# Will this change to a Trainium2 kernel pass its check?

The kernel runs 3 model parts in a row (switch, bloom560, glmedge) on the 8 cores of one Trainium2 chip. It is written with Tile and Bass and kept as a source tree under src/, which a build step joins into one file. The check builds it, runs it in the instruction-level simulator with the race detector on, and compares the outputs with a reference. The source before the change passes.

## The change

~~~diff
--- a/src/common/exchange.py
+++ b/src/common/exchange.py
@@ -2,32 +2,38 @@
 from concourse.replica_groups import get_cc_xor_peer_info
 from src.common.arena import BF
 from src.common.kernel import CORES
-def exchange(k, parts, **pattern):
-    sent = k.nc.gpsimd.remote_dma_broadcast_local_sem_inc * len(parts)
-    with k.tc.collective(replica_groups=CORES, shared_outs=[out for out, _ in parts], sems=len(parts) + 1) as cc:
+def exchange(k, parts, then=None, moves=(), **pattern):
+    n, sent = len(parts), k.nc.gpsimd.remote_dma_broadcast_local_sem_inc * len(parts)
+    outs = [out for out, _ in parts] + [every for _, every, _ in moves]
+    with k.tc.collective(replica_groups=CORES, shared_outs=outs, sems=n + 1 + len(moves)) as cc:
         for (out, in_), sem in zip(parts, cc.sems):
-            inc = cc.remote_dma_broadcast_einops(out, in_, remote_sem=sem, local_sem=cc.sems[-1], **pattern)
+            inc = cc.remote_dma_broadcast_einops(out, in_, remote_sem=sem, local_sem=cc.sems[n], **pattern)
             cc.wait_inc(sem, inc, acquire=[out])
-        cc.wait_inc(cc.sems[-1], sent, acquire_for_writing=[in_ for _, in_ in parts], block_collective=True)
+        cc.wait_inc(cc.sems[n], sent, acquire_for_writing=[in_ for _, in_ in parts], block_collective=True)
+        if then:
+            then()
+            send_to_rank0(k, cc, moves, cc.sems[n + 1 :])
 def on_rank0(k, work):
     for arm in k.tc.SwitchCoreId([mybir.EngineType.SP], n=128):
         if arm.logical % 8 == 0:
             work()
 def to_rank0(k, moves):
-    tc = k.tc
-    with tc.collective(replica_groups=CORES, shared_outs=[every for _, every, _ in moves], sems=len(moves), stream=moves[0][0].tensor.name) as cc:
-        for arm in tc.SwitchCoreId([mybir.EngineType.Pool], n=128):
-            rank = arm.logical % 8
-            if rank:
-                peer = get_cc_xor_peer_info(arm.logical, rank, node_id_4=arm.node_id_4)
-                route = dict(pid=peer.peer_pid, routing_id=peer.peer_routing_id, dma_engine_mask=peer.peer_dma_mask)
-                for (part, _, place), sem in zip(moves, cc.sems):
-                    cc.remote_dma(place(rank), part, remote_sem=sem, **route)
-                continue
+    with k.tc.collective(replica_groups=CORES, shared_outs=[every for _, every, _ in moves], sems=len(moves), stream=moves[0][0].tensor.name) as cc:
+        send_to_rank0(k, cc, moves, cc.sems, barrier=True)
+def send_to_rank0(k, cc, moves, sems, barrier=False):
+    for arm in k.tc.SwitchCoreId([mybir.EngineType.Pool], n=128):
+        rank = arm.logical % 8
+        if rank:
+            peer = get_cc_xor_peer_info(arm.logical, rank, node_id_4=arm.node_id_4)
+            route = dict(pid=peer.peer_pid, routing_id=peer.peer_routing_id, dma_engine_mask=peer.peer_dma_mask)
+            for (part, _, place), sem in zip(moves, sems):
+                cc.remote_dma(place(rank), part, remote_sem=sem, **route)
+            continue
+        if barrier:
             cc.wait_entry_barrier(synchronizes=[])
-            masks = [get_cc_xor_peer_info(arm.logical ^ r, r, node_id_4=arm.node_id_4).peer_dma_mask for r in range(1, 8)]
-            for (_, every, _), sem in zip(moves, cc.sems):
-                cc.wait_inc(sem, sum(mask.bit_count() for mask in masks), acquire=[every])
+        masks = [get_cc_xor_peer_info(arm.logical ^ r, r, node_id_4=arm.node_id_4).peer_dma_mask for r in range(1, 8)]
+        for (_, every, _), sem in zip(moves, sems):
+            cc.wait_inc(sem, sum(mask.bit_count() for mask in masks), acquire=[every])
 class Rows:
     def __init__(self, k, tile, out):
         self.k, self.tile = k, tile
@@ -47,9 +53,9 @@
     def own(self):
         for tile, _, cols in self.tiles:
             self.k.nc.scalar.dma_start(out=self.out[0:16, cols], in_=tile[0:16, :])
-    def send(self):
+    def moves(self):
         place = lambda every: lambda rank: every[16 * rank : 16 * rank + 16, :]
-        to_rank0(self.k, [(tile[0:16, :], every[:, :], place(every)) for tile, every, _ in self.tiles])
+        return [(tile[0:16, :], every[:, :], place(every)) for tile, every, _ in self.tiles]
     def store(self):
         for _, every, cols in self.tiles:
             self.k.nc.sync.dma_start(out=self.out[16:, cols], in_=every[16:, :])
--- a/src/common/stream.py
+++ b/src/common/stream.py
@@ -1,4 +1,4 @@
-RING = 16
+RING = 8
 class Stream:
     def __init__(self, tc):
         self.queue = tc.nc.sync
--- a/src/glmedge/front.py
+++ b/src/glmedge/front.py
@@ -17,17 +17,18 @@
     one = dve(v.tensor_copy(a.y1b[:, lo:mid], a.ps[:, lo:mid]))
     finished(k, dve, "y1b")
     dve.wait(v, one)
-    first = dve(mean_square(nc, v, a.junk3[:], a.y1b[:, lo:mid], R, a.r3[:, 0:1]))
+    dve.wait(v, dve(mean_square(nc, v, a.junk3[:], a.y1b[:, lo:mid], R, a.r3[:, 0:1])))
+    first = dve(v.tensor_scalar(a.r3[:, 0:1], a.r3[:, 0:1], EPS, None, op0=ALU.add))
     beside()
-    dve.wait(v, first)
     pe.wait(s, done[1])
-    act.wait(v, act(mean_square(nc, s, a.gate3[:, 0:512], a.ps[:, mid:hi], R, a.r3[:, 1:2])))
-    total = dve(v.tensor_scalar(a.r3[:, 0:1], a.r3[:, 0:1], a.r3[:, 1:2], EPS, op0=ALU.add, op1=ALU.add))
+    squared = act(mean_square(nc, s, a.gate3[:, 0:512], a.ps[:, mid:hi], R, a.r3[:, 1:2]))
+    act.wait(v, squared)
     two = dve(v.tensor_copy(a.y1b[:, mid:hi], a.ps[:, mid:hi]))
     finished(k, dve, "y1b")
-    dve.wait(s, total)
-    act.wait(s, act(s.activation(a.r3[:, 0:1], a.r3[:, 0:1], ACTF.Ln)))
-    rstd = act(s.activation(a.r3[:, 0:1], a.r3[:, 0:1], ACTF.Exp, scale=-0.5))
+    act.wait(s, squared)
+    dve.wait(s, first)
+    act.wait(s, act(s.activation(a.r3[:, 1:2], a.r3[:, 1:2], ACTF.Ln, bias=a.r3[:, 0:1])))
+    rstd = act(s.activation(a.r3[:, 0:1], a.r3[:, 1:2], ACTF.Exp, scale=-0.5))
     dve.wait(v, two)
     return rstd
 def scale(k, rstd):
--- a/src/schedule.py
+++ b/src/schedule.py
@@ -30,9 +30,7 @@
         y1.send()
         glm.feed(k)
         on_rank0(k, lambda: (y1.own(), y1.store()))
-        exchange(k, [(a.parts3_0[:], a.part3_0[:]), (a.parts3_1[:], a.part3_1[:])], rearrange="R (S j) f -> S (R j) f", sizes=dict(j=16))
-        glm.finish(k)
-        y2.own()
-        y2.send()
+        parts = [(a.parts3_0[:], a.part3_0[:]), (a.parts3_1[:], a.part3_1[:])]
+        exchange(k, parts, lambda: (glm.finish(k), y2.own()), y2.moves(), rearrange="R (S j) f -> S (R j) f", sizes=dict(j=16))
         on_rank0(k, y2.store)
 
--- a/src/switch/outproj.py
+++ b/src/switch/outproj.py
@@ -21,10 +21,13 @@
     for i, (lo, hi) in enumerate(WIDE):
         pe.wait(s, ticks[i])
         squared = act(mean_square(nc, s, a.junk_s[:, lo:hi], a.ps[:, lo:hi], D, a.rr[:, i : i + 1]))
-    act.wait(v, squared)
-    dve.wait(s, dve(v.tensor_scalar(a.rr[:, 0:1], a.rr[:, 0:1], a.rr[:, 1:2], EPS, op0=ALU.add, op1=ALU.add)))
-    act.wait(s, act(s.activation(a.rr[:, 0:1], a.rr[:, 0:1], ACTF.Ln)))
-    rstd = act(s.activation(a.rr[:, 0:1], a.rr[:, 0:1], ACTF.Exp, scale=-0.5))
+        if i == 0:
+            act.wait(v, squared)
+            first = dve(v.tensor_scalar(a.rr[:, 0:1], a.rr[:, 0:1], EPS, None, op0=ALU.add))
+    act.wait(s, squared)
+    dve.wait(s, first)
+    act.wait(s, act(s.activation(a.rr[:, 1:2], a.rr[:, 1:2], ACTF.Ln, bias=a.rr[:, 0:1])))
+    rstd = act(s.activation(a.rr[:, 0:1], a.rr[:, 1:2], ACTF.Exp, scale=-0.5))
     warm(k, 6, 6)
     act.wait(v, rstd)
     act.wait(s, rstd)
@@ -37,5 +40,4 @@
             rows = a.ps[:, 1024 * (h + 1) + lo : 1024 * (h + 1) + hi]
             pe.wait(eng, pe(nc.tensor.matmul(rows, a.sel[:, h, :], a.h1[:, lo:hi], start=True, stop=True)))
             c(copy(a.sent[:, h, lo:hi], rows))
-    warm(k, 6, 9)
 
--- a/src/switch/route.py
+++ b/src/switch/route.py
@@ -9,6 +9,7 @@
     st.load(a.gown, a.gown[:], src(g, k.pid_sp * 256, (2048, 4), (8, 32), (1, 8)))
 def masks(k):
     nc, a, v, dve, ps = k.nc, k.a, k.nc.vector, k.dve, k.a.bank(7)
+    warm(k, 6, 1)
     v.tensor_copy(a.gownf[:], a.gown[:])
     v.tensor_scalar(a.mall[:], a.gall[:], 0.0, None, op0=ALU.not_equal)
     dve.wait(v, dve(v.tensor_scalar(a.counti[:, 1:2], a.counti[:, 0:1], 2, 7, op0=ALU.logical_shift_right, op1=ALU.bitwise_and)))
@@ -18,7 +19,6 @@
     v.tensor_copy(a.mine[:, 0:1], a.sums[:, bass.ds(k.pid, 1)])
     dve.wait(v, dve(v.tensor_scalar(a.owner[:], a.count[:, 0:8].unsqueeze(2).broadcast_to([128, 8, 16]), a.core[:], None, op0=ALU.is_equal)))
     dve.wait(nc.tensor, dve(v.tensor_tensor(a.split[:], a.owner[:, :, 0:8], a.sums[:].unsqueeze(1).broadcast_to([128, 8, 8]), op=ALU.mult)))
-    warm(k, 6, 2)
     nc.tensor.matmul(ps[:, 0:8], a.below[:], a.mown[:], start=True, stop=True)
     nc.tensor.matmul(ps[:, 16:17], a.owner[:].rearrange("p d j -> p (d j)"), a.mine[:, 0:1], start=True, stop=True)
     k.pe.wait(v, k.pe(nc.tensor.matmul(ps[0:1, 64:128], a.ones[:, 0:1], a.split[:].rearrange("p r c -> p (r c)"), start=True, stop=True)))
--- a/src/switch/sections.py
+++ b/src/switch/sections.py
@@ -109,15 +109,16 @@
         outproj.begin(k)
         touch(k, pe="wo1", act="sent", dve="h1", bank=6, spare=5)
         warm(k, 6, 2)
-        ticks = outproj.project(k)
-        outproj.select(k, ticks)
+        constants.build_rows(k)
+        route.gated(k)
+        k.dve(k.nc.vector.tensor_copy(a.gm1f[:], a.gm1[:]))
+        ready = route.receiver(k)
+        outproj.select(k, outproj.project(k))
         finished(k, k.act, "sent")
         finished(k, k.dve, "sent")
         resume(k)
-        constants.build_rows(k)
-        route.gated(k)
-        k.dve(k.nc.vector.tensor_copy(a.gm1f[:], a.gm1[:]))
-        route.turn(k, route.receiver(k))
+        route.turn(k, ready)
+        warm(k, 5, 8)
 def expert(k):
     nc, a = k.nc, k.a
     with section(
~~~

## Review

The change touches src/switch/sections.py, which holds the sections of the switch model. Which tiles, warm-ups and waits stand around the section whose order changes there?

~~~text
$ cat -n src/switch/sections.py | sed -n '62,141p'
62	        x.square(7)
63	        x.rstd(3)
64	        for i in range(4, 8):
65	            x.scale(i)
66	            if i % 2:
67	                x.turn(i // 2)
68	        k.dve.wait(nc.gpsimd, k.dve.n)
69	        ones = k.pool(nc.gpsimd.memset(a.v1[:, :, :, 64:65], 1.0))
70	        late = constants.build(k)
71	        zeros = k.pool(nc.gpsimd.memset(a.mix1[:], 0.0))
72	        bloom_load.load_qkv(k, prepare.zero(k))
73	        bloom_load.load_vectors(k)
74	        columns.load_turned(k)
75	        bloom_load.load_up(k, (0,))
76	        keys = [qkv.keys(k, 0, first_k, on_act=True)]
77	        for b in range(3):
78	            x.out(1, b)
79	        landed(nc.tensor, got_w[qkv.V])
80	        keys[0][0].wait(nc.tensor, keys[0][1])
81	        qkv.project_v(k, 0, x, range(2))
82	        second_k = qkv.project(k, qkv.K, 1, x)
83	        queries = qkv.queries(k, 0, first_q, on_act=True)
84	        k.dve.wait(nc.vector, sides)
85	        own = qkv.own(k, 0, queries)
86	        first_v = qkv.project_v(k, 0, x, range(2, 4))
87	        keys.append(qkv.keys(k, 1, second_k, on_act=True))
88	        first_v = qkv.values(k, 0, first_v, ones)
89	        for ticket in got_b:
90	            nc.vector.wait_ge(*ticket)
91	        k.pool.wait(nc.vector, zeros)
92	        k.pool.wait(nc.scalar, zeros)
93	        k.pool.wait(nc.tensor, late)
94	        attention.Attention(k, x, ones, {0: [*keys, (k.dve, own)], 1: [(k.act, first_v)]}).run()
95	def dispatch(k):
96	    a = k.a
97	    with section(
98	        k, "switch_dispatch",
99	        pe="ps ident selg compact xo got1 wo1 sel h1 zeros below mown owner mine ones split blocks nrowb",
100	        act="ps zeros junk_s rr h1",
101	        dve="ps gown gownf mown rank sel pos16 selg gall mall sums mine core owner split nrow nrowb cnt ncmax row16 same16 counti gm1 gm1f val compact count comb expand h1 rr",
102	    ):
103	        rest(k, "mix1")
104	        bloom_load.load_up(k, (1,))
105	        bloom_load.load_out_projection(k, (0,))
106	        route.masks(k)
107	        route.sender(k)
108	        finished(k, k.dve, "flag")
109	        outproj.begin(k)
110	        touch(k, pe="wo1", act="sent", dve="h1", bank=6, spare=5)
111	        warm(k, 6, 2)
112	        ticks = outproj.project(k)
113	        outproj.select(k, ticks)
114	        finished(k, k.act, "sent")
115	        finished(k, k.dve, "sent")
116	        resume(k)
117	        constants.build_rows(k)
118	        route.gated(k)
119	        k.dve(k.nc.vector.tensor_copy(a.gm1f[:], a.gm1[:]))
120	        route.turn(k, route.receiver(k))
121	def expert(k):
122	    nc, a = k.nc, k.a
123	    with section(
124	        k, "switch_experts",
125	        pe="ps sent_in compact hc w_e_gate w_e_up hid1 w_e_down expand eo zeros",
126	        act="ps zeros gm1f hc relu1 eo back wraw2 ga2f wqkv2",
127	        dve="ps gm1f hc relu1 hid1 eo back alibi2 slope2 ga2 gx2 gm2 bm2 ga2f gx2f gm2f bm2f wqkv2 wext2",
128	        pool="hid1 alibi2",
129	    ):
130	        touch(k, pe="compact", act="hc relu1", dve="hid1")
131	        warm(k, 5, 5)
132	        tail = k.pool(nc.gpsimd.memset(a.hid1[:, :, experts.SLOTS :], 0.0))
133	        got_down = load.load_expert(k, "down")
134	        bloom_load.load_out_projection(k, (1,))
135	        bloom_load.load_up(k, (3, 4, 5, 6))
136	        ready = experts.compaction(k)
137	        aside = prepare.alongside(k)
138	        hid = experts.gate_up(k, ready, aside)
139	        for _ in aside:
140	            pass
141	        experts.expand(k, hid, experts.down(k, hid, tail, got_down))
~~~

From where do the imports of src/switch/sections.py take section, resume, finished and rest?

~~~text
$ cat -n src/switch/sections.py | sed -n '1,61p'
1	from src.bloom560 import load as bloom_load
2	from src.bloom560 import prepare
3	from src.common import columns, constants
4	from src.common.norm import LN_EXP
5	from src.common.order import finished, section
6	from src.common.stream import landed, rest, resume
7	from src.common.warm import touch, warm
8	from src.switch import attention, experts, front, load, outproj, qkv, route
9	def attend(k):
10	    nc, a = k.nc, k.a
11	    with section(
12	        k, "switch_attention",
13	        pe="ps ident zeros x1all h1t w_raw qa1 qb1 k1 p1 pt1 v1 nat1 flip",
14	        act="ps x1all junk_s r1 ga1f h1t qf1 k1 v1 s1 negm1 p1 pt1 mix1",
15	        dve="ps ga1 ga1f x1all junk_v r1 h1t side sides k1 qf1 qa1 qb1 bias_a bias_b s1 negm1 pt1 rec1 nat1 mix1",
16	        pool=constants.ALL + " gx2 bx2 wext2 v1 mix1",
17	    ):
18	        nc.scalar.preload_act_table_set(LN_EXP)
19	        k.find_half()
20	        first = constants.begin(k)
21	        k.pool.wait(nc.tensor, first)
22	        warm(k, 3, 10)
23	        got_x = front.load_x(k, 0) | front.load_x(k, 1)
24	        got_c = columns.direct(k, a.ga1, "switch_g_a", 6)
25	        got_x |= front.load_x(k, 2)
26	        got_w = qkv.load_w(k, (qkv.K,))
27	        got_x |= front.load_x(k, 3)
28	        got_w |= qkv.load_w(k, (qkv.Q, qkv.V))
29	        x = front.Tokens(k, got_x)
30	        sides = constants.sides(k, first)
31	        for i in range(4):
32	            x.square(i)
33	            if i % 2:
34	                x.rstd(i // 2)
35	        nc.vector.wait_ge(*got_c)
36	        gain = k.dve(nc.vector.tensor_copy(a.ga1f[:], a.ga1[:]))
37	        k.dve.wait(nc.scalar, gain)
38	        for i in range(4):
39	            x.scale(i)
40	            if i % 2:
41	                x.turn(i // 2)
42	        k.find_index()
43	        got_b = load.load_bias(k)
44	        load.load_out_projection(k)
45	        load.load_own_tokens(k)
46	        route.load_gates(k)
47	        columns.direct(k, a.gm1, "switch_g_m", 6)
48	        load.load_expert(k, "gate")
49	        load.load_expert(k, "up")
50	        x.square(4)
51	        k.dve.wait(nc.vector, gain)
52	        x.out(0, 1)
53	        x.square(5)
54	        x.rstd(2)
55	        x.out(0, 0)
56	        x.out(0, 2)
57	        landed(nc.tensor, got_w[qkv.K])
58	        first_k = qkv.project(k, qkv.K, 0, x)
59	        landed(nc.tensor, got_w[qkv.Q])
60	        first_q = qkv.project(k, qkv.Q, 0, x)
61	        x.square(6)
~~~

What do src/common/order.py's helpers wait for, and which of them mark a tile as released?

~~~text
$ cat -n src/common/order.py | sed -n '1,32p'
1	from contextlib import contextmanager
2	class Counter:
3	    def __init__(self, tc, name, engine):
4	        self.sem, self.engine, self.n = tc.alloc_semaphore(name), engine, 0
5	        self.seen = {}
6	    def __call__(self, ins, by=1):
7	        ins.then_inc(self.sem, by)
8	        self.n += by
9	        return self.n
10	    def wait(self, engine, tick):
11	        if tick > self.seen.get(engine, 0):
12	            engine.wait_ge(self.sem, tick)
13	            self.seen[engine] = tick
14	    def reset(self):
15	        self.n, self.seen = 0, {}
16	def finished(k, counter, *names):
17	    k.early.setdefault((counter.sem, counter.n), []).extend(getattr(k.a, x)[:] for x in names)
18	@contextmanager
19	def section(k, name, **uses):
20	    counters = dict(pe=k.pe, act=k.act, dve=k.dve, pool=k.pool)
21	    for c in counters.values():
22	        c.reset()
23	    k.stream.reset()
24	    k.early, done = {}, {}
25	    with k.tc.tile_critical(name=name, done=done):
26	        yield
27	        for which, names in uses.items():
28	            c = counters[which]
29	            assert c.n, (name, which)
30	            done.setdefault((c.sem, c.n), []).extend(getattr(k.a, x)[:] for x in names.split())
31	        for key, tensors in (*k.early.items(), *k.stream.done.items()):
32	            done.setdefault(key, []).extend(tensors)
~~~

The change edits src/switch/route.py in masks and moves the calls of gated and receiver before select, while turn stays behind resume. Which tiles and PSUM banks do these functions write and read, and on which engines?

~~~text
$ cat -n src/switch/route.py | sed -n '1,79p'
1	import concourse.bass as bass
2	from src.common.arena import BF
3	from src.common.kernel import ALU, AX, src
4	from src.common.warm import warm
5	from src.switch.config import SLOTS, WINDOW
6	def load_gates(k):
7	    g, st, a = k.ins["switch_gates"], k.stream, k.a
8	    st.load(a.gall, a.gall[:], g[:, :].rearrange("(p i) c -> p i c", i=8))
9	    st.load(a.gown, a.gown[:], src(g, k.pid_sp * 256, (2048, 4), (8, 32), (1, 8)))
10	def masks(k):
11	    nc, a, v, dve, ps = k.nc, k.a, k.nc.vector, k.dve, k.a.bank(7)
12	    v.tensor_copy(a.gownf[:], a.gown[:])
13	    v.tensor_scalar(a.mall[:], a.gall[:], 0.0, None, op0=ALU.not_equal)
14	    dve.wait(v, dve(v.tensor_scalar(a.counti[:, 1:2], a.counti[:, 0:1], 2, 7, op0=ALU.logical_shift_right, op1=ALU.bitwise_and)))
15	    v.tensor_copy(a.core[:], a.counti[:, 1:2])
16	    v.tensor_scalar(a.mown[:], a.gown[:], 0.0, None, op0=ALU.not_equal)
17	    dve.wait(v, dve(v.tensor_reduce(a.sums[:], a.mall[:].rearrange("p i c -> p c i"), axis=AX.X, op=ALU.add)))
18	    v.tensor_copy(a.mine[:, 0:1], a.sums[:, bass.ds(k.pid, 1)])
19	    dve.wait(v, dve(v.tensor_scalar(a.owner[:], a.count[:, 0:8].unsqueeze(2).broadcast_to([128, 8, 16]), a.core[:], None, op0=ALU.is_equal)))
20	    dve.wait(nc.tensor, dve(v.tensor_tensor(a.split[:], a.owner[:, :, 0:8], a.sums[:].unsqueeze(1).broadcast_to([128, 8, 8]), op=ALU.mult)))
21	    warm(k, 6, 2)
22	    nc.tensor.matmul(ps[:, 0:8], a.below[:], a.mown[:], start=True, stop=True)
23	    nc.tensor.matmul(ps[:, 16:17], a.owner[:].rearrange("p d j -> p (d j)"), a.mine[:, 0:1], start=True, stop=True)
24	    k.pe.wait(v, k.pe(nc.tensor.matmul(ps[0:1, 64:128], a.ones[:, 0:1], a.split[:].rearrange("p r c -> p (r c)"), start=True, stop=True)))
25	def sender(k):
26	    nc, a, v, dve, pe, ps = k.nc, k.a, k.nc.vector, k.dve, k.pe, k.a.bank(7)
27	    warm(k, 6, 3)
28	    dve(v.tensor_copy(a.nrowb[:, 0:1], ps[:, 16:17]))
29	    v.tensor_copy(a.nrow[:, 0:1], ps[:, 16:17])
30	    v.tensor_copy(a.cnt[0:1, :], ps[0:1, 64:128])
31	    ranks = dve(v.scalar_tensor_tensor(a.rank[:], ps[:, 0:8], 1.0, a.mown[:], op0=ALU.add, op1=ALU.mult))
32	    dve.wait(nc.tensor, ranks)
33	    before = pe(nc.tensor.matmul(ps[:, 17:18], a.blocks[:], a.nrowb[:, 0:1], start=True, stop=True))
34	    dve.wait(v, ranks)
35	    dve.wait(v, dve(v.tensor_scalar(a.rank[:], a.rank[:], -1.0, None, op0=ALU.add)))
36	    wide = lambda x: x.unsqueeze(2).broadcast_to([128, 8, 16])
37	    for h in range(2):
38	        sel, pos = a.sel[:, h, :].rearrange("p (c j) -> p c j", c=8), a.pos16[:, h, :].unsqueeze(1).broadcast_to([128, 8, 16])
39	        last = v.tensor_tensor(sel, wide(a.rank[:]), pos, op=ALU.is_equal)
40	    dve(last)
41	    pe.wait(v, before)
42	    v.tensor_copy(a.nrow[:, 1:2], ps[:, 17:18])
43	    overflow(k)
44	def gated(k):
45	    a, v = k.a, k.nc.vector
46	    for h in range(2):
47	        sel, selg = (x[:, h, :].rearrange("p (c j) -> p c j", c=8) for x in (a.sel, a.selg))
48	        last = v.tensor_tensor(selg, sel, a.gown[:].unsqueeze(2).broadcast_to([128, 8, 16]), op=ALU.mult)
49	    return k.dve(last)
50	def receiver(k):
51	    a, v, dve = k.a, k.nc.vector, k.dve
52	    dve.wait(v, dve.n)
53	    v.tensor_scalar(a.val[:, 0, :], a.row16[:], a.nrow[:, 0:1], None, op0=ALU.is_lt)
54	    dve.wait(v, dve(v.tensor_scalar(a.val[:, 1, :], a.row16[:], a.nrow[:, 1:2], 1.0, op0=ALU.add, op1=ALU.add)))
55	    dve.wait(v, dve(v.tensor_tensor(a.val[:, 0, :], a.val[:, 0, :], a.val[:, 1, :], op=ALU.mult)))
56	    dve.wait(v, dve(v.tensor_scalar(a.val[:, 0, :], a.val[:, 0, :], -1.0, None, op0=ALU.add)))
57	    v.tensor_scalar(a.compact[:, 0, :], a.count[:], a.val[:, 0, 0:1], None, op0=ALU.is_equal)
58	    return dve(v.tensor_scalar(a.compact[:, 1, :], a.count[:], a.val[:, 0, 1:2], None, op0=ALU.is_equal))
59	def overflow(k):
60	    a, v, dve = k.a, k.nc.vector, k.dve
61	    one = lambda i: a.ncmax[0:1, i : i + 1]
62	    v.tensor_reduce(one(9), a.cnt[0:1, :], axis=AX.X, op=ALU.max)
63	    dve.wait(v, dve(v.tensor_reduce(a.ncmax[0:1, 0:8], a.cnt[0:1, :].rearrange("p (r c) -> p c r", c=8), axis=AX.X, op=ALU.add)))
64	    dve.wait(v, dve(v.tensor_reduce(one(8), a.ncmax[0:1, 0:8], axis=AX.X, op=ALU.max)))
65	    dve.wait(v, dve(v.tensor_scalar(one(8), one(8), float(SLOTS), None, op0=ALU.is_gt)))
66	    dve.wait(v, dve(v.tensor_scalar(one(9), one(9), float(WINDOW), None, op0=ALU.is_gt)))
67	    dve.wait(v, dve(v.tensor_tensor(one(10), one(8), one(9), op=ALU.max)))
68	    dve(v.tensor_copy(a.flag[0:1, 0:1], one(10)))
69	def turn(k, ready):
70	    nc, a, v = k.nc, k.a, k.nc.vector
71	    bank = a.bank(7, dtype=BF)
72	    k.dve.wait(nc.tensor, ready)
73	    for h in range(2):
74	        nc.tensor.transpose(bank[:, 128 * h : 128 * h + 128], a.selg[:, h, :], a.ident[:])
75	        for s in range(2):
76	            last = nc.tensor.transpose(bank[:, 256 + 256 * s + 128 * h : 384 + 256 * s + 128 * h], a.compact[:, h, 128 * s : 128 * s + 128], a.ident[:])
77	    k.pe.wait(v, k.pe(last))
78	    v.tensor_copy(a.comb[:].rearrange("p h t -> p (h t)"), bank[:, 0:256])
79	    k.dve(v.tensor_copy(a.expand[:].rearrange("p s h t -> p (s h t)"), bank[:, 256:768]))
~~~

The change edits select in src/switch/outproj.py, both the variance sum and the final warm. Which PSUM columns do project and select use, and which waits guard the rr tile?

~~~text
$ cat -n src/switch/outproj.py | sed -n '1,40p'
1	from src.common.arena import BF
2	from src.common.kernel import ACTF, ALU
3	from src.common.norm import mean_square
4	from src.common.warm import warm
5	from src.switch.config import D, EPS
6	WIDE = ((0, 512), (512, 768))
7	def begin(k):
8	    for lo, hi in WIDE:
9	        k.nc.tensor.matmul(k.a.ps[:, lo:hi], k.a.ident[:], k.a.xo[:, lo:hi], start=True, stop=False)
10	def project(k):
11	    nc, a = k.nc, k.a
12	    ticks = []
13	    for lo, hi in WIDE:
14	        for r in range(8):
15	            last = nc.tensor.matmul(a.ps[:, lo:hi], a.got1[:, r, :], a.wo1[:, r, lo:hi], start=False, stop=r == 7)
16	        ticks.append(k.pe(last))
17	    return ticks
18	def select(k, ticks):
19	    nc, a, pe, act, dve = k.nc, k.a, k.pe, k.act, k.dve
20	    v, s = nc.vector, nc.scalar
21	    for i, (lo, hi) in enumerate(WIDE):
22	        pe.wait(s, ticks[i])
23	        squared = act(mean_square(nc, s, a.junk_s[:, lo:hi], a.ps[:, lo:hi], D, a.rr[:, i : i + 1]))
24	    act.wait(v, squared)
25	    dve.wait(s, dve(v.tensor_scalar(a.rr[:, 0:1], a.rr[:, 0:1], a.rr[:, 1:2], EPS, op0=ALU.add, op1=ALU.add)))
26	    act.wait(s, act(s.activation(a.rr[:, 0:1], a.rr[:, 0:1], ACTF.Ln)))
27	    rstd = act(s.activation(a.rr[:, 0:1], a.rr[:, 0:1], ACTF.Exp, scale=-0.5))
28	    warm(k, 6, 6)
29	    act.wait(v, rstd)
30	    act.wait(s, rstd)
31	    wide = dve(v.tensor_scalar_mul(a.h1[:, 0:512], a.ps[:, 0:512], a.rr[:, 0:1]))
32	    act.wait(nc.tensor, act(s.activation(a.h1[:, 512:D], a.ps[:, 512:D], ACTF.Copy, scale=a.rr[:, 0:1])))
33	    for lo, hi in WIDE[::-1]:
34	        if lo == 0:
35	            dve.wait(nc.tensor, wide)
36	        for h, eng, c, copy in ((1, v, dve, v.tensor_copy), (0, s, act, s.copy)):
37	            rows = a.ps[:, 1024 * (h + 1) + lo : 1024 * (h + 1) + hi]
38	            pe.wait(eng, pe(nc.tensor.matmul(rows, a.sel[:, h, :], a.h1[:, lo:hi], start=True, stop=True)))
39	            c(copy(a.sent[:, h, lo:hi], rows))
40	    warm(k, 6, 9)
~~~

The change adds a warm on bank 5, drops the last warm on bank 6 in select, and shortens and moves one on bank 6 in masks. What does warm in src/common/warm.py read and write, and does it leave a bank written?

~~~text
$ cat -n src/common/warm.py | sed -n '1,16p'
1	from src.common.kernel import ACTF
2	def warm(k, bank, n):
3	    out = k.a.bank(bank) if isinstance(bank, int) else bank
4	    for _ in range(n):
5	        k.nc.tensor.matmul(out, k.a.zeros[:, 0:128], k.a.zeros[:], start=True, stop=True)
6	def touch(k, pe="", act="", dve="", bank=7, spare=6):
7	    nc, column = k.nc, k.a.first_column
8	    for name in pe.split():
9	        nc.tensor.matmul(k.a.bank(bank)[0:1, 0:1], column(name), k.a.zeros[:, 0:1], start=True, stop=True)
10	    for names, eng, c, row in ((act, nc.scalar, k.act, 0), (dve, nc.vector, k.dve, 32)):
11	        cells = [column(name) for name in names.split()] + [k.a.bank(spare)[row : row + 1, 0:1]]
12	        for cell in cells:
13	            rows = slice(0, 128) if cell.shape[0] == 128 else slice(row, row + 1)
14	            last = eng.activation(cell, k.a.zeros[rows, 0:1], ACTF.Copy) if eng is nc.scalar else eng.memset(cell, 0.0)
15	        c.wait(eng, c(last))
16	    return k.dve.n
~~~

The change edits RING in src/common/stream.py from 16 to 8. What does the ring count, which semaphore stands behind it, and who waits on it?

~~~text
$ cat -n src/common/stream.py | sed -n '1,26p'
1	RING = 16
2	class Stream:
3	    def __init__(self, tc):
4	        self.queue = tc.nc.sync
5	        self.ring = [tc.alloc_semaphore(f"load{i}") for i in range(RING)]
6	        self.next, self.counts, self.done = 0, [0] * RING, {}
7	    def reset(self):
8	        self.counts, self.done = [0] * RING, {}
9	    def load(self, tensor, out, in_):
10	        i = self.next
11	        self.next = (i + 1) % RING
12	        sem = self.ring[i]
13	        if self.counts[i]:
14	            self.queue.wait_ge(sem, self.counts[i])
15	        self.queue.dma_start(out=out, in_=in_).then_inc(sem, 16)
16	        self.counts[i] += 16
17	        self.done.setdefault((sem, self.counts[i]), []).append(tensor[:])
18	        return sem, self.counts[i]
19	def landed(engine, *tickets):
20	    for sem, count in tickets:
21	        engine.wait_ge(sem, count)
22	def rest(k, name):
23	    k.stream.load(getattr(k.a, name), k.a.first_column(name)[0:1, :], k.ins["bloom560_b_o"][0:1].unsqueeze(0))
24	def resume(k):
25	    k.act.wait(k.stream.queue, k.act.n)
26	    k.dve.wait(k.stream.queue, k.dve.n)
~~~

The change edits the rms step in src/glmedge/front.py. Which waits order r3, junk3, gate3, y1b and the PSUM columns there before the change?

~~~text
$ cat -n src/glmedge/front.py | sed -n '1,35p'
1	import concourse.bass as bass
2	from src.common.kernel import ACTF, ALU
3	from src.common.order import finished
4	from src.common.norm import mean_square
5	from src.bloom560.outproj import HALVES
6	from src.glmedge.config import EPS, R
7	def constants(k):
8	    a, g, pool = k.a, k.nc.gpsimd, k.pool
9	    pool.wait(g, pool(g.memset(a.strip3[:], 0.0)))
10	    pool(g.affine_select(out=a.strip3[:], in_=a.strip3[:], pattern=[[-2, 240]], compare_op=ALU.not_equal, fill=1.0, base=223, channel_multiplier=1))
11	def own_rows(k):
12	    return k.dve(k.nc.vector.tensor_copy(k.a.own3[:], k.a.strip3[:, bass.ds(112 - k.pid * 16, 128)]))
13	def round_rows(k, done, beside):
14	    nc, a, pe, v, s, dve, act = k.nc, k.a, k.pe, k.nc.vector, k.nc.scalar, k.dve, k.act
15	    (lo, mid), (_, hi) = HALVES
16	    pe.wait(v, done[0])
17	    one = dve(v.tensor_copy(a.y1b[:, lo:mid], a.ps[:, lo:mid]))
18	    finished(k, dve, "y1b")
19	    dve.wait(v, one)
20	    first = dve(mean_square(nc, v, a.junk3[:], a.y1b[:, lo:mid], R, a.r3[:, 0:1]))
21	    beside()
22	    dve.wait(v, first)
23	    pe.wait(s, done[1])
24	    act.wait(v, act(mean_square(nc, s, a.gate3[:, 0:512], a.ps[:, mid:hi], R, a.r3[:, 1:2])))
25	    total = dve(v.tensor_scalar(a.r3[:, 0:1], a.r3[:, 0:1], a.r3[:, 1:2], EPS, op0=ALU.add, op1=ALU.add))
26	    two = dve(v.tensor_copy(a.y1b[:, mid:hi], a.ps[:, mid:hi]))
27	    finished(k, dve, "y1b")
28	    dve.wait(s, total)
29	    act.wait(s, act(s.activation(a.r3[:, 0:1], a.r3[:, 0:1], ACTF.Ln)))
30	    rstd = act(s.activation(a.r3[:, 0:1], a.r3[:, 0:1], ACTF.Exp, scale=-0.5))
31	    dve.wait(v, two)
32	    return rstd
33	def scale(k, rstd):
34	    k.act.wait(k.nc.vector, rstd)
35	    k.dve(k.nc.vector.tensor_scalar_mul(k.a.z4[0:32, :], k.a.y1b[0:32, :], k.a.r3[0:32, 0:1]))
~~~

Answer: turn waits on the tick from receiver, which the change moves before select. Hazards: H1 warm on bank 5 against the copy of rows at columns 2560 and on in select; H4 RING 8; H5 rr and r3. For H1, what columns does bank(5) name?

~~~text
$ cat -n src/common/arena.py | sed -n '1,40p'
1	from concourse import mybir
2	BF, F32, I32 = mybir.dt.bfloat16, mybir.dt.float32, mybir.dt.int32
3	SIZE = {BF: 2, F32: 4, I32: 4}
4	BYTES = 210_944
5	W0 = 0
6	WD2, WU2, WO2, WQ2 = 0, 65_536, 131_072, 147_456
7	A0 = 158_208
8	C0 = 206_848
9	def nbytes(free, dtype):
10	    n = SIZE[dtype]
11	    for x in free:
12	        n *= x
13	    return n
14	class Arena:
15	    def __init__(self, tc, *plans):
16	        nc = tc.nc
17	        nc.alloc_sbuf_tensor("arena", [128, BYTES], mybir.dt.uint8)
18	        base = nc.sbuf_base - BYTES
19	        self.plan = {}
20	        for plan in plans:
21	            for name, (offset, free, dtype) in plan.items():
22	                assert name not in self.plan and offset % 32 == 0 and offset + nbytes(free, dtype) <= BYTES, name
23	                self.plan[name] = (offset, free, dtype)
24	                setattr(self, name, nc.alloc_sbuf_tensor_at(name, [128, *free], dtype, offset=base + offset))
25	        self.ps = nc.alloc_psum_tensor("ps", [128, 4096], F32)
26	    def first_column(self, name):
27	        column = getattr(self, name)[:]
28	        while len(column.shape) > 2:
29	            column = column[:, 0]
30	        return column[:, 0:1]
31	    def bank(self, b, n=1, dtype=F32):
32	        view = self.ps[:, 512 * b : 512 * (b + n)]
33	        return view if dtype == F32 else view.bitcast(dtype)
34	def stack(base, *items, end=BYTES):
35	    plan, at = {}, base
36	    for name, free, dtype in items:
37	        plan[name] = (at, free, dtype)
38	        at += -(-nbytes(free, dtype) // 32) * 32
39	    assert at <= end, (items[-1][0], at, end)
40	    return plan
~~~

Answer: src/common/arena.py line 32 gives bank b the columns 512*b to 512*b+512, so bank 5 is 2560 to 3072. H1 depends on how the race detector judges two unordered accesses. Which documentation lines describe how the race detector orders accesses and whether PSUM is included?

~~~text
$ grep -rnE '[Rr]ace.?detect|vector clock|happens.before' docs
(library or docs, not printed)
~~~

The PSUM page at lines 189 and 206 speaks of bank conflicts. What exactly does that page say the detector reports?

~~~text
$ cat -n docs/trainium-docs/memories/02-psum.md | sed -n '180,225p'
(library or docs, not printed)
~~~

Answer: the PSUM page says that the simulator's race detector reports a PsumBankConflict when accesses by two engines to the same bank and 32-partition quadrant are not ordered, whatever bytes they touch. H1 and the moved tail of dispatch also depend on what build_rows does, as it now stands before select. Which engine runs build_rows in src/common/constants.py, and does it make the tensor engine wait?

~~~text
$ cat -n src/common/constants.py | sed -n '1,56p'
1	import concourse.bass as bass
2	from src.common.arena import BF, C0, F32, stack
3	from src.common.columns import NT
4	from src.common.kernel import ALU
5	PLAN = stack(
6	    C0,
7	    ("vrows", [128], BF), ("vquads", [512], BF),
8	    ("cols", [NT], F32),
9	    ("ga1", [6], BF), ("gm1", [6], BF), ("ga1f", [6], F32), ("gm1f", [6], F32),
10	    ("ident", [128], BF),
11	    ("flip", [128], BF),
12	    ("below", [128], BF),
13	    ("blocks", [128], BF),
14	    ("ones", [128], BF),
15	    ("zeros", [512], BF),
16	    ("same16", [16], BF),
17	    ("side", [4], F32),
18	    ("sides", [2], F32),
19	)
20	ALL = "side ident flip below blocks ones zeros count pos16 counti"
21	def ramp(k, tile, fill, compare, pattern, base=0, step=1):
22	    return k.nc.gpsimd.affine_select(out=tile, in_=tile, pattern=pattern, compare_op=compare, fill=fill, base=base, channel_multiplier=step)
23	def begin(k):
24	    a, g, pool = k.a, k.nc.gpsimd, k.pool
25	    g.memset(a.zeros[:], 0.0)
26	    g.memset(a.side[:], 1.0)
27	    pool.wait(g, pool(g.memset(a.ident[:], 0.0)))
28	    ramp(k, a.ident[:], 1.0, ALU.not_equal, [[-1, 128]])
29	    for i in range(3):
30	        base, step = (-64, 1) if i == 1 else (63, -1)
31	        last = ramp(k, a.side[:, i : i + 1], 0.0, ALU.is_ge, [[0, 1]], base=base, step=step)
32	    return pool(last)
33	def build(k):
34	    a, g, pool = k.a, k.nc.gpsimd, k.pool
35	    for tile in (a.flip, a.below, a.blocks):
36	        g.memset(tile[:], 0.0)
37	    early = pool(g.memset(a.ones[:], 1.0))
38	    pool.wait(g, early)
39	    ramp(k, a.flip[:], 1.0, ALU.not_equal, [[1, 128]], base=-127)
40	    ramp(k, a.below[:], 1.0, ALU.is_ge, [[-1, 128]])
41	    ramp(k, a.blocks[:], 0.0625, ALU.is_ge, [[-16, 8], [0, 16]])
42	    g.iota(a.counti[:, 0:192], pattern=[[1, 192]], base=0, channel_multiplier=0)
43	    pool.wait(g, pool(g.iota(a.counti[:, 192:256], pattern=[[1, 64]], base=128, channel_multiplier=0)))
44	    pool.wait(g, pool(g.tensor_copy(a.count[:], a.counti[:])))
45	    pool.wait(g, pool(g.iota(a.counti[:, 0:32], pattern=[[16, 2], [1, 16]], base=0, channel_multiplier=0)))
46	    pool.wait(g, pool(g.tensor_copy(a.pos16[:].rearrange("p a j -> p (a j)"), a.counti[:, 0:32])))
47	    return pool(g.iota(a.counti[:, 0:1], pattern=[[0, 1]], base=0, channel_multiplier=1))
48	def sides(k, early):
49	    k.pool.wait(k.nc.vector, early)
50	    return k.dve(k.nc.vector.tensor_copy(k.a.sides[:], k.a.side[:, bass.ds(k.half, 2)]))
51	def build_rows(k):
52	    a, v, dve = k.a, k.nc.vector, k.dve
53	    dve.wait(v, dve(v.tensor_scalar(a.counti[:, 0:1], a.counti[:, 0:1], 15, None, op0=ALU.bitwise_and)))
54	    dve.wait(v, dve(v.tensor_copy(a.row16[:, 0:1], a.counti[:, 0:1])))
55	    v.tensor_scalar(a.same16[:], a.count[:, 0:16], a.row16[:, 0:1], None, op0=ALU.is_equal)
56	    return dve(v.tensor_scalar(a.row16[:, 1:2], a.row16[:, 0:1], 16.0, None, op0=ALU.add))
~~~

Answers: build_rows runs on vector; src/common/constants.py line 15 makes zeros 512 wide, and each matmul of warm(k, 5, 8) writes all of bank 5. H1 (bank 5) stays open and likely fires on the lines read, since src/switch/outproj.py lines 35 to 39 give the tensor engine no wait behind the vector copy. Does the check on the changed kernel report that conflict?

## Verdict

1. The change computes ready (route.receiver) before select and appends warm(k, 5, 8) after route.turn.
2. In src/switch/outproj.py lines 33 to 39, h=1, lo=512 writes columns 1024*2+512=2560 to 2048+768=2816; the vector engine copies them to sent. arena.py line 32 puts bank 5 at 2560 to 3072. zeros is 512 wide (constants.py line 15), and warm writes the whole bank.
3. Before, ready was a later vector tick than that copy, so turn's wait (route.py line 72) put the tensor engine behind it, and the trailing warm used bank 6.
4. Now ready precedes wide, on which line 35 already waits, and wide is an older tick than the copy's; at turn's wait Counter.wait (order.py lines 10 to 13) then issues nothing. pe.wait on line 38 holds the reader only; resume holds the load queue. Nothing orders the warm behind the copy. This weighs most: an unordered read and write of bank 5, a PSUM bank conflict.
5. rr and r3: the sums use separate columns, and squared, first and rstd are waited for; closed.
6. RING 8: within a section, stream.py lines 13 and 14 make the load queue wait for the earlier load on reuse; the lines read show no cycle, so likely harmless.

Forecast: data race.

## The check

~~~text
tile_stack_switch_bloom560_glmedge.py: 40 modules, 1762 lines
E   concourse.bass_interp.WorkerRaceCondition: Worker process crashed during simulation: 1 (exit code 1), 2 (exit code 1), 3 (exit code 1), 4 (exit code 1), 5 (exit code 1), 6 (exit code 1), 7 (exit code 1), 8 (exit code 1)
E   Worker 1 raised bass_rust.PsumBankConflict: PSUM bank conflict (core 0): PE WRITE(ps) and the earlier DVE READ(ps) both use PSUM bank 5, partitions 0-31, and nothing orders them: the earlier instruction is DVE instruction #113 and engine PE is only synchronized with DVE instructions through #112. Two engines may not access one 2048-byte PSUM bank within the same 32-partition quadrant at the same time, reads included and whether or not their bytes overlap (here partitions 0-127 on DVE and 0-127 on PE): the bank is one single-ported RAM per partition and the hardware does not arbitrate. On trn2 the NEFF runs to completion and NRT reports TRAINIUM_NC_ERROR_TYPE_PSUM_COLLISION (NRT_EXEC_COMPLETED_WITH_ERR, code 1004), a colliding read can return corrupted data and a colliding Activation or DVE write is mostly dropped; measured for every pairing of a PE write, an Activation read or write and a DVE read or write in one block, clean across quadrants and across banks. Order the two with a semaphore wait, or put them on different banks. (neuron-cc's scheduler fences such pairs, in a pass 
E   Prior Instruction I-1221 : DVE TensorCopy wait:S[pe]>=60 out=[dt.bfloat16@timed_kernel/sent_140_set+1280:[[1536, 128], [1, 256]]] in=[dt.float32@ps_set+2560:[[4096, 128], [1, 256]]]  update:S[dve]++1 layer=timed_kernel
E   Current Instruction I-1243 :  PE Matmult out=[dt.float32@ps_set+2560:[[4096, 128], [1, 512]]] in=[dt.bfloat16@timed_kernel/zeros_106_set:[[512, 128], [1, 512]], dt.bfloat16@timed_kernel/zeros_106_set:[[512, 128], [1, 128]]] start_tensor_calc=True stop_tensor_calc=True tile_size=(128, 128) tile_position=(0, 0)  layer=timed_kernel
E   Prior READ AP: PhysicalAccessPattern(ap=[[4096, 128], [1, 256]], offset=2560, dtype=dt.float32, dynamic_ap_info=None, memref='ps', memsetref='ps_set', shape_register=None, bass_ap=None)
E   Current WRITE AP: PhysicalAccessPattern(ap=[[4096, 128], [1, 512]], offset=2560, dtype=dt.float32, dynamic_ap_info=None, memref='ps', memsetref='ps_set', shape_register=None, bass_ap=None)
E   Prior Instruction Traceback:
E     File "test_sim_stack_switch_bloom560_glmedge.py", line 1161, in test_tile_stack_switch_bloom560_glmedge
E       _rtest()
E     File "test_sim_stack_switch_bloom560_glmedge.py", line 867, in test_tile_stack_switch_bloom560_glmedge
E       _ret = tile_stack_switch_bloom560_glmedge_kernel(tc, ins, outs)
E     File "src/main.py:29, in tile_stack_switch_bloom560_glmedge_kernel
E       schedule__run(k)
E     File "src/schedule.py:14, in schedule__run
E       switch_sections__dispatch(k)
E     File "src/switch/sections.py:116, in switch_sections__dispatch
E       switch_outproj__select(k, switch_outproj__project(k))
E     File "src/switch/outproj.py:42, in switch_outproj__select
E       c(copy(a.sent[:, h, lo:hi], rows))
E   Current Instruction Traceback:
E     File "test_sim_stack_switch_bloom560_glmedge.py", line 1161, in test_tile_stack_switch_bloom560_glmedge
E       _rtest()
E     File "test_sim_stack_switch_bloom560_glmedge.py", line 867, in test_tile_stack_switch_bloom560_glmedge
E       _ret = tile_stack_switch_bloom560_glmedge_kernel(tc, ins, outs)
E     File "src/main.py:29, in tile_stack_switch_bloom560_glmedge_kernel
E       schedule__run(k)
E     File "src/schedule.py:14, in schedule__run
E       switch_sections__dispatch(k)
E     File "src/switch/sections.py:121, in switch_sections__dispatch
E       common_warm__warm(k, 5, 8)
E     File "src/common/warm.py:5, in common_warm__warm
E       k.nc.tensor.matmul(out, k.a.zeros[:, 0:128], k.a.zeros[:], start=True, stop=True)
E   (The other workers' errors are in this exception's `raised`, and on stderr.)
1 failed
~~~

## Finding the cause

The run answered yes: PsumBankConflict on bank 5, with PE synchronized to vector instruction 112 while the copy is number 113. The pair is src/switch/outproj.py line 42 and src/switch/sections.py line 121. Does moving the last warm to bank 6, which the old final warm of select used, let the changed kernel pass?

The message names a PE write of PSUM bank 5 (columns 2560 to 3072) by warm(k, 5, 8) at src/switch/sections.py line 121, unordered with the vector read of columns 2560 to 2816 at src/switch/outproj.py line 42, the copy into sent for h=1. The copy is vector instruction 113; PE knows vector instructions through 112, the tick wide. The change computes ready before select, so the wait in route.turn asks for an older tick than wide and Counter.wait emits nothing. Before, that wait followed the copy, and the trailing warm used bank 6. The added line warm(k, 5, 8) sets the conflict off. Columns 3072 to 3584 of bank 6 lie outside the rows of select, which end at 2816.

~~~diff
--- a/src/switch/sections.py
+++ b/src/switch/sections.py
@@ -118,7 +118,7 @@
         finished(k, k.dve, "sent")
         resume(k)
         route.turn(k, ready)
-        warm(k, 5, 8)
+        warm(k, 6, 8)
 def expert(k):
     nc, a = k.nc, k.a
     with section(
~~~

The bank 5 conflict should disappear, because the last eight matmuls of dispatch write bank 6, where the lines read show touch and warm writing from the tensor engine alone in this section. The check likely passes; a later fault in the exchange with its nested sends would be the remaining risk.

~~~text
tile_stack_switch_bloom560_glmedge.py: 40 modules, 1762 lines
E   concourse.bass_interp.WorkerRaceCondition: Worker process crashed during simulation: 1 (exit code 1), 2 (exit code 1), 3 (exit code 1), 4 (exit code 1), 5 (exit code 1), 6 (exit code 1), 7 (exit code 1), 8 (exit code 1)
E   Worker 1 raised bass_rust.PsumBankConflict: PSUM bank conflict (core 0): Activation WRITE(ps) and the earlier PE WRITE(ps) both use PSUM bank 6, partitions 0-31, and nothing orders them: the earlier instruction is PE instruction #413 and engine Activation is only synchronized with PE instructions through #409. Two engines may not access one 2048-byte PSUM bank within the same 32-partition quadrant at the same time, reads included and whether or not their bytes overlap (here partitions 0-127 on PE and 0-0 on Activation): the bank is one single-ported RAM per partition and the hardware does not arbitrate. On trn2 the NEFF runs to completion and NRT reports TRAINIUM_NC_ERROR_TYPE_PSUM_COLLISION (NRT_EXEC_COMPLETED_WITH_ERR, code 1004), a colliding read can return corrupted data and a colliding Activation or DVE write is mostly dropped; measured for every pairing of a PE write, an Activation read or write and a DVE read or write in one block, clean across quadrants and across banks. Order the two with a semaphore wait, or put them on different banks. (neuron-cc's scheduler fences suc
E   Prior Instruction I-1246 :  PE Matmult out=[dt.float32@ps_set+3072:[[4096, 128], [1, 512]]] in=[dt.bfloat16@timed_kernel/zeros_106_set:[[512, 128], [1, 512]], dt.bfloat16@timed_kernel/zeros_106_set:[[512, 128], [1, 128]]] start_tensor_calc=True stop_tensor_calc=True tile_size=(128, 128) tile_position=(0, 0)  layer=timed_kernel
E   Current Instruction I-1283 : ACT Activation wait:S[DMAHOSTGEN0_88]>=16 out=[dt.float32@ps_set+3072:[[4096, 1], [1, 1]]] in=[dt.bfloat16@timed_kernel/zeros_106_set:[[512, 1], [1, 1]], 0, 1, 0] func=ActivationFunctionType.Copy  update:S[act]++1 layer=timed_kernel
E   Prior WRITE AP: PhysicalAccessPattern(ap=[[4096, 128], [1, 512]], offset=3072, dtype=dt.float32, dynamic_ap_info=None, memref='ps', memsetref='ps_set', shape_register=None, bass_ap=None)
E   Current WRITE AP: PhysicalAccessPattern(ap=[[4096, 1], [1, 1]], offset=3072, dtype=dt.float32, dynamic_ap_info=None, memref='ps', memsetref='ps_set', shape_register=None, bass_ap=None)
E   Prior Instruction Traceback:
E     File "test_sim_stack_switch_bloom560_glmedge.py", line 1161, in test_tile_stack_switch_bloom560_glmedge
E       _rtest()
E     File "test_sim_stack_switch_bloom560_glmedge.py", line 867, in test_tile_stack_switch_bloom560_glmedge
E       _ret = tile_stack_switch_bloom560_glmedge_kernel(tc, ins, outs)
E     File "src/main.py:29, in tile_stack_switch_bloom560_glmedge_kernel
E       schedule__run(k)
E     File "src/schedule.py:14, in schedule__run
E       switch_sections__dispatch(k)
E     File "src/switch/sections.py:121, in switch_sections__dispatch
E       common_warm__warm(k, 6, 8)
E     File "src/common/warm.py:5, in common_warm__warm
E       k.nc.tensor.matmul(out, k.a.zeros[:, 0:128], k.a.zeros[:], start=True, stop=True)
E   Current Instruction Traceback:
E     File "test_sim_stack_switch_bloom560_glmedge.py", line 1161, in test_tile_stack_switch_bloom560_glmedge
E       _rtest()
E     File "test_sim_stack_switch_bloom560_glmedge.py", line 867, in test_tile_stack_switch_bloom560_glmedge
E       _ret = tile_stack_switch_bloom560_glmedge_kernel(tc, ins, outs)
E     File "src/main.py:29, in tile_stack_switch_bloom560_glmedge_kernel
E       schedule__run(k)
E     File "src/schedule.py:17, in schedule__run
E       switch_sections__expert(k)
E     File "src/switch/sections.py:131, in switch_sections__expert
E       common_warm__touch(k, pe="compact", act="hc relu1", dve="hid1")
E     File "src/common/warm.py:14, in common_warm__touch
E       last = eng.activation(cell, k.a.zeros[rows, 0:1], common_kernel__ACTF.Copy) if eng is nc.scalar else eng.memset(cell, 0.0)
E   (The other workers' errors are in this exception's `raised`, and on stderr.)
1 failed
~~~

The run showed the bank 5 conflict gone but a new one: warm(k, 6, 8) carries no tick, so touch in expert writes bank 6 unordered. A bank is sought that vector and scalar have left and that the next section meets first on the tensor engine. Which banks do the functions in src/switch/experts.py use, and who touches them first?

~~~text
$ cat -n src/switch/experts.py | sed -n '1,77p'
1	from src.common.kernel import ACTF, ALU, chain
2	from src.switch.config import FT, KT, SLOTS
3	from src.switch.outproj import WIDE
4	def compaction(k):
5	    nc, a, pe = k.nc, k.a, k.pe
6	    ticks = []
7	    for bank, tiles in ((2, (0, 1)), (3, (2, 3)), (4, (4,)), (7, (5,))):
8	        outs = {t: a.bank(bank)[:, 256 * (t % 2) : 256 * (t % 2) + SLOTS] for t in tiles}
9	        for t in tiles:
10	            last = chain(nc, outs[t], ((a.sent_in[:, h, t::KT], a.compact[:, h, 0:SLOTS]) for h in range(2)))
11	        on_act = bank in (2, 4)
12	        eng, c = (nc.scalar, k.act) if on_act else (nc.vector, k.dve)
13	        pe.wait(eng, pe(last))
14	        for t in tiles:
15	            scale = a.gm1f[:, t : t + 1]
16	            ins = nc.scalar.activation(a.hc[:, t, :], outs[t], ACTF.Copy, scale=scale) if on_act else nc.vector.tensor_scalar_mul(a.hc[:, t, :], outs[t], scale)
17	            ticks.append((c, c(ins)))
18	    return ticks
19	def gate_up(k, ready, aside):
20	    nc, a, pe, dve, v, s = k.nc, k.a, k.pe, k.dve, k.nc.vector, k.nc.scalar
21	    ticks = []
22	    def arriving():
23	        for t, (c, tick) in enumerate(ready):
24	            c.wait(nc.tensor, tick)
25	            yield a.w_e_gate[:, t, 0::FT], a.hc[:, t, :]
26	    for m in range(FT):
27	        out, cols = a.bank((5, 6, 4, 7)[m % 4]), slice(m, None, FT)
28	        if m >= 4:
29	            dve.wait(nc.tensor, ticks[m - 4])
30	        if m:
31	            chain(nc, out[:, 0:SLOTS], ((a.w_e_gate[:, t, cols], a.hc[:, t, :]) for t in range(KT)))
32	        else:
33	            for t, (w, x) in enumerate(arriving()):
34	                nc.tensor.matmul(out[:, 0:SLOTS], w, x, start=t == 0, stop=t == KT - 1)
35	        tick = pe(chain(nc, out[:, 256 : 256 + SLOTS], ((a.w_e_up[:, t, cols], a.hc[:, t, :]) for t in range(KT))))
36	        pe.wait(s, tick)
37	        if m >= 2:
38	            dve.wait(s, ticks[m - 2])
39	        k.act.wait(v, k.act(s.activation(a.relu1[:, m % 2, :], out[:, 0:SLOTS], ACTF.Relu)))
40	        ticks.append(dve(v.tensor_tensor(a.hid1[:, m, 0:SLOTS], a.relu1[:, m % 2, :], out[:, 256 : 256 + SLOTS], op=ALU.mult)))
41	        next(aside, None)
42	    return ticks
43	def down(k, hid, zeros, got):
44	    nc, a, pe = k.nc, k.a, k.pe
45	    k.pool.wait(nc.tensor, zeros)
46	    done = []
47	    for (lo, hi), low, high in zip(WIDE, (2, 3), (4, 7)):
48	        first, second = a.bank(low)[:, 0 : hi - lo], a.bank(high)[:, 0 : hi - lo]
49	        for m in range(FT):
50	            k.dve.wait(nc.tensor, hid[m])
51	            if lo == 0 and m % 4 == 0:
52	                nc.tensor.wait_ge(*got[m // 4])
53	            last = nc.tensor.matmul(first, a.hid1[:, m, 0:128], a.w_e_down[:, m, lo:hi], start=m == 0, stop=m == FT - 1)
54	        pe.wait(nc.scalar, pe(last))
55	        done.append((k.act, k.act(nc.scalar.copy(a.eo[:, 0, lo:hi], first))))
56	        for m in range(FT):
57	            part = second[64 * (m % 2) : 64 * (m % 2) + 64, :]
58	            last = nc.tensor.matmul(part, a.hid1[:, m, 128:192], a.w_e_down[:, m, lo:hi], start=m < 2, stop=m >= FT - 2)
59	        pe.wait(nc.vector, pe(last))
60	        done.append((k.dve, k.dve(nc.vector.tensor_copy(a.eo[:, 1, lo:hi], second))))
61	    return done
62	def expand(k, hid, done):
63	    nc, a, pe, dve = k.nc, k.a, k.pe, k.dve
64	    dve.wait(nc.tensor, hid[FT - 1])
65	    for (lo, hi), ready, banks in zip(WIDE, (done[:2], done[2:]), ((5, 6), (3, 3))):
66	        for c, tick in ready:
67	            c.wait(nc.tensor, tick)
68	        for h in range(2):
69	            out = a.bank(banks[h])[:, (hi - lo) * h * (lo > 0) : (hi - lo) * (h * (lo > 0) + 1)]
70	            last = chain(nc, out, ((a.expand[:, s, h, :], a.eo[:, s, lo:hi]) for s in range(2)))
71	            if lo == 0:
72	                eng, c, copy = (nc.vector, dve, nc.vector.tensor_copy) if h else (nc.scalar, k.act, nc.scalar.copy)
73	                pe.wait(eng, pe(last))
74	                c(copy(a.back[:, h, lo:hi], out))
75	        if lo:
76	            pe.wait(nc.scalar, pe(last))
77	            k.act(nc.scalar.copy(a.back[:, :, lo:hi], a.bank(3).rearrange("p (h f) -> p h f", h=2)))
~~~

Between dispatch and expert, src/schedule.py calls read_flag from src/switch/fallback.py, and expert calls prepare.alongside. Does src/switch/fallback.py access PSUM before a tick of the tensor engine?

~~~text
$ cat -n src/switch/fallback.py | sed -n '1,44p'
1	import concourse.bass as bass
2	from src.common.arena import BF
3	from src.common.kernel import ACTF, ALU, chain
4	from src.switch.config import E, FT, KT
5	from src.switch.outproj import WIDE
6	def tokens(k):
7	    nc, a = k.nc, k.a
8	    turned = a.bank(2, dtype=BF)[:, 0:768]
9	    for t in range(KT):
10	        nc.tensor.transpose(turned[:, 128 * t : 128 * t + 128], a.h1[:, t::KT], a.ident[:])
11	    for t in range(KT):
12	        nc.vector.tensor_scalar_mul(a.ft[:, t, :], turned[:, 128 * t : 128 * t + 128], a.gm1f[:, t : t + 1])
13	    nc.vector.memset(a.facc[:], 0.0)
14	def part(k, e, m):
15	    nc, a, ins, out = k.nc, k.a, k.ins, k.a.bank(3)
16	    columns = bass.ds(m * 128, 128)
17	    for i, name in enumerate(("gate", "up")):
18	        nc.sync.dma_start(out=a.fw[:, i, :, :], in_=ins[f"switch_w_{name}"][bass.ds(e, 1), :, columns].rearrange("e (p k) f -> p (e k) f", p=128))
19	    nc.sync.dma_start(out=a.fd[:], in_=ins["switch_w_down"][bass.ds(e, 1), columns, :].rearrange("e p f -> p (e f)"))
20	    for i in range(2):
21	        chain(nc, out[:, 128 * i : 128 * i + 128], ((a.fw[:, i, t, :], a.ft[:, t, :]) for t in range(KT)))
22	    nc.scalar.activation(a.frelu[:], out[:, 0:128], ACTF.Relu)
23	    nc.vector.tensor_tensor(a.fhid[:], a.frelu[:], out[:, 128:256], op=ALU.mult)
24	    nc.vector.tensor_copy(a.fgate[:], a.gownf[:, bass.ds(e, 1)])
25	    for lo, hi in WIDE:
26	        y = a.ps[:, 2048 + lo : 2048 + hi]
27	        nc.tensor.matmul(y, a.fhid[:], a.fd[:, lo:hi], start=True, stop=True)
28	        nc.vector.scalar_tensor_tensor(a.facc[:, lo:hi], y, a.fgate[:], a.facc[:, lo:hi], op0=ALU.mult, op1=ALU.add)
29	def add(k):
30	    nc, a = k.nc, k.a
31	    nc.vector.tensor_copy(a.fterm[:, 0, :], a.facc[:])
32	    nc.vector.tensor_tensor(a.fterm[:, 1, :], a.facc[:], a.fterm[:, 0, :], op=ALU.subtract)
33	    for i in range(2):
34	        for lo, hi in WIDE:
35	            nc.tensor.matmul(a.ps[:, lo:hi], a.ident[:], a.fterm[:, i, lo:hi], start=False, stop=i == 1, skip_group_check=True)
36	    nc.vector.memset(a.comb[:], 0.0)
37	def read_flag(k):
38	    return k.nc.values_load(k.a.flag[0:1, 0:1], min_val=0, max_val=1)
39	def fallback(k, flag):
40	    with k.tc.If(flag != 0, preferred_fallthrough_block=False):
41	        tokens(k)
42	        with k.tc.For_i(0, E, 1) as e, k.tc.For_i(0, FT, 1) as m:
43	            part(k, e, m)
44	        add(k)
~~~

The aside work of expert comes from src/bloom560/prepare.py, named by the import in src/switch/sections.py. Does prepare.alongside write or read a PSUM bank on vector, scalar or pool?

~~~text
$ cat -n src/bloom560/prepare.py | sed -n '1,59p'
1	from src.bloom560.config import BIG, KIN
2	from src.common import columns
3	from src.common.arena import BF
4	from src.common.kernel import ACTF, ALU
5	def zero(k):
6	    a, g = k.a, k.nc.gpsimd
7	    for tile in (a.gx2, a.bx2):
8	        g.memset(tile[:], 0.0)
9	    return k.pool(g.memset(a.wext2[:, :, 4:6, :], 0.0))
10	def pad(k):
11	    a, v = k.a, k.nc.vector
12	    k.act.wait(v, k.act.n)
13	    v.memset(a.qa2[64:128, :], 0.0)
14	    v.memset(a.qb2[0:64, :], 0.0)
15	    k.dve(v.memset(a.v2[:, :, :, 64:65], 1.0))
16	def alongside(k):
17	    a, g, v, s, pool, dve, act = k.a, k.nc.gpsimd, k.nc.vector, k.nc.scalar, k.pool, k.dve, k.act
18	    ints = a.alibi2[:, 1, :].bitcast(a.counti.dtype)
19	    pool.wait(v, pool(g.iota(ints, pattern=[[1, 1024]], base=-896, channel_multiplier=-1)))
20	    dve.wait(v, dve(v.tensor_scalar_mul(a.alibi2[:, 0, :], ints, a.slope2[:, 0:1])))
21	    yield
22	    scaled = dve(v.tensor_scalar_mul(a.alibi2[:, 1, :], ints, a.slope2[:, 1:2]))
23	    yield
24	    dve.wait(g, scaled)
25	    for h in range(2):
26	        out = a.alibi2[:, h, :]
27	        last = g.affine_select(out=out, in_=out, pattern=[[-1, 1024]], compare_op=ALU.is_ge, fill=-BIG, base=896, channel_multiplier=1)
28	    pool(last)
29	    for f, b in ((a.ga2f, a.ga2), (a.gx2f, a.gx2), (a.gm2f, a.gm2)):
30	        v.tensor_copy(f[:], b[:])
31	    cast = dve(v.tensor_copy(a.bm2f[:], a.bm2[:]))
32	    dve.wait(s, cast)
33	    dve.wait(v, cast)
34	    scaled = None
35	    for t in range(KIN + 1):
36	        if scaled is not None:
37	            act.wait(v, scaled)
38	            out = a.wqkv2[0:43, t - 1, :, :]
39	            dve(v.scalar_tensor_tensor(out, a.wext2[0:43, :, t - 1, :], a.gx2f[0:43, t - 1 : t], out, op0=ALU.mult, op1=ALU.add))
40	        if t < KIN:
41	            scaled = act(s.activation(a.wqkv2[:, t, :, :], a.wraw2[:, :, t, :], ACTF.Copy, scale=a.ga2f[:, t : t + 1]))
42	        yield
43	def biases(k):
44	    nc, a, v, pe, dve = k.nc, k.a, k.nc.vector, k.pe, k.dve
45	    pe.wait(v, pe(columns.turn(k, a.bank(7))))
46	    cols = dve(v.tensor_copy(a.cols[:], a.bank(7).bitcast(BF)[:, 0 : columns.NT]))
47	    dve.wait(nc.tensor, cols)
48	    pad(k)
49	    for m in range(3):
50	        out = a.bank(7)[:, m : m + 1]
51	        for t in range(KIN):
52	            nc.tensor.matmul(out, a.wraw2[:, m, t, :], a.ba2[:, t : t + 1], start=t == 0, stop=False)
53	        for t in range(KIN):
54	            last = nc.tensor.matmul(out, a.wext2[0:43, m, t, :], a.bx2[0:43, t : t + 1], start=False, stop=t == KIN - 1)
55	    pe.wait(v, pe(last))
56	    dve.wait(v, cols)
57	    at = columns.AT["bloom560_b_q"]
58	    dve.wait(v, dve(v.tensor_tensor(a.bias2[:, 0:3], a.bank(7)[:, 0:3], a.cols[:, at : at + 3], op=ALU.add)))
59	    return dve(v.tensor_scalar(a.bias2[:, 3:4], a.bias2[:, 0:1], 0.125, None, op0=ALU.mult))
~~~

Answer: experts.py uses banks 2 to 7 and meets bank 5 first on the tensor engine, with a tick before each reader; fallback.py line 35 adds to columns 0 to 768, so banks 0 and 1 are live. prepare.alongside touches no bank in lines 16 to 42. Does bank 5 pass when the warm waits for the copies into sent?

The message names an Activation write of bank 6 by touch at src/switch/sections.py line 131, unordered with PE instruction 413, a matmul of the trailing warm at line 121. Activation knows PE instructions through 409, and warm (src/common/warm.py lines 2 to 5) carries no tick, so the section's PE tick is that of the last transpose in route.turn. The scalar cell of touch has the default spare=6. Bank 6 was therefore the wrong place for untracked matmuls at the section's end. Bank 5 suits the end, because expert meets it first on PE and ticks before its readers, but its earlier reader, the copy into sent at src/switch/outproj.py line 42, must be waited for. The change's trailing warm and its early ready set off the bank 5 conflict; the first try's warm on bank 6, behind the last tensor-engine tick of dispatch, set off the other.

~~~diff
--- a/src/switch/sections.py
+++ b/src/switch/sections.py
@@ -117,8 +117,10 @@
         finished(k, k.act, "sent")
         finished(k, k.dve, "sent")
         resume(k)
+        sent = k.dve.n
         route.turn(k, ready)
-        warm(k, 6, 8)
+        k.dve.wait(k.nc.tensor, sent)
+        warm(k, 5, 8)
 def expert(k):
     nc, a = k.nc, k.a
     with section(
~~~

Both bank conflicts should disappear: the tensor engine waits for the vector copies into sent before it writes bank 5, and touch in expert writes bank 6, whose earlier matmuls precede a tick. The check likely passes; a later report about the nested exchange remains possible.

~~~text
tile_stack_switch_bloom560_glmedge.py: 40 modules, 1764 lines
Relative error of output 0 in the simulator: 4.139e-03
Relative error of output 1 in the simulator: 6.875e-03
Relative error of output 2 in the simulator: 7.987e-03
1 passed
~~~

The fix was run again with one part left out at a time (lines of the changed kernel):
- src/switch/sections.py:120: needed; without it: E   NameError: name 'sent' is not defined
- src/switch/sections.py:121: needed; without it: E   concourse.bass_interp.WorkerRaceCondition: Worker process crashed during simulation: 1 (exit code 1), 2 (exit code 1), 3 (exit code 1), 4 (exit code 1), 5 (exit code 1), 6 (exit code 1), 7 (exit c

## Why

In src/switch/sections.py the change computed ready before select, so the wait in route.turn asked for a vector tick older than wide, on which the tensor engine had already waited, and Counter.wait issued nothing. The added warm(k, 5, 8) then wrote bank 5 of ps unordered with the vector copy into sent at src/switch/outproj.py line 42. The first run reported this as PsumBankConflict; with the same warm behind a wait for the vector copies, the last run passed.

The first try slipped in judging bank 6 within dispatch alone: touch in expert writes it from Activation, and the warm behind turn's tick took none of its own.

In these runs the last warm of dispatch failed where another engine's access of its bank, before or after it, was unordered with it, and held where both sides were ordered.

Read before the verdict: src/switch/sections.py:62-141, src/switch/sections.py:1-61, src/common/order.py:1-32, src/switch/route.py:1-79, src/switch/outproj.py:1-40, src/common/warm.py:1-16, src/common/stream.py:1-26, src/glmedge/front.py:1-35, src/common/arena.py:1-40, docs/trainium-docs/memories/02-psum.md:180-225, src/common/constants.py:1-56.
